# Will this change to a Trainium2 kernel pass its check?

The kernel runs 3 model parts in a row (bertl, olmo1, exaone) on the 8 cores of one Trainium2 chip. It is written with Tile and Bass and kept as a source tree under src/, which a build step joins into one file. The check builds it, runs it in the instruction-level simulator with the race detector on, and compares the outputs with a reference. The source before the change passes.

## The change

~~~diff
--- a/src/exaone/attend.py
+++ b/src/exaone/attend.py
@@ -4,22 +4,24 @@
 def turn(k):
     nc, t = k.nc, k.t
     pe, ve = k.pe[3], k.ve[3]
-    qT, qb = t["e_qT"], t["e_qb"]
+    qb = t["e_qb"][:].rearrange("p b c g -> p (b c g)")
     with k.section("e_turn") as ends:
         bank = k.bank[5][:].bitcast(BF)
         for g in range(5):
             ins = nc.tensor.transpose(bank[:, g * B : (g + 1) * B], t["e_qd"][:, g, :, :].rearrange("b d e -> b (d e)"), t["ident"][0:B, 0:B])
         pe.up(ins)
         after(nc.vector, pe)
-        ve.up(nc.vector.tensor_copy(qT[:], bank[:, 0 : 5 * B].rearrange("p (g b) -> p g b", g=5)))
-        after(nc.vector, ve)
-        ve.up(nc.vector.tensor_tensor(qb[:], t["eye16"][:].unsqueeze(3).to_broadcast([P, B, B, 4]), qT[:, 0:4, :].rearrange("p g b -> p b g").unsqueeze(1).to_broadcast([P, B, B, 4]), ALU.mult))
+        for g in range(4):
+            ve.up(nc.vector.tensor_copy(qb[:, g :: 4 * B + 4], bank[:, g * B : (g + 1) * B]))
+        ve.up(nc.vector.tensor_copy(t["e_kn"][:], bank[:, 4 * B : 5 * B]))
         end(ends, pe, t["e_qd"], t["ident"])
-        end(ends, ve, qT, qb, t["eye16"], k.bank[5])
+        end(ends, ve, t["e_kn"], t["e_qb"], k.bank[5])
+def clear(k):
+    k.nc.gpsimd.memset(k.t["e_qb"][:], 0.0)
 def scores(k):
     nc, t = k.nc, k.t
     pe, ve, ac = k.pe[3], k.ve[3], k.ac[3]
-    qT, qb, p, sm = t["e_qT"], t["e_qb"], t["e_p"], t["e_sm"]
+    kn, qb, p, sm = t["e_kn"], t["e_qb"], t["e_p"], t["e_sm"]
     best, total, new, inv = (sm[:, i : i + 1] for i in range(4))
     both, last = [k.bank[6], k.bank[7]], k.bank[4]
     with k.section("e_scores") as ends:
@@ -30,7 +32,7 @@
                 e = slice(par * 64, par * 64 + 64)
                 nc.tensor.matmul(both[par][0:64, :], qb[e, b, :, :].rearrange("p b g -> p (b g)"), t[f"e_kT{b // 4}"][e, b % 4, :], start=b == 0, stop=b == B - 1)
         for b in range(B):
-            ins = nc.tensor.matmul(last[0:64, 0:1], qb[0:64, b, :, :].rearrange("p b g -> p (b g)"), qT[0:64, 4, b : b + 1], start=b == 0, stop=b == B - 1)
+            ins = nc.tensor.matmul(last[0:64, 0:1], qb[0:64, b, :, :].rearrange("p b g -> p (b g)"), kn[0:64, b : b + 1], start=b == 0, stop=b == B - 1)
         pe.up(ins)
         after(nc.vector, pe)
         ve.up(nc.vector.tensor_reduce(best, both[0][0:64, :], X, ALU.max))
@@ -56,7 +58,7 @@
         ve.up(nc.vector.tensor_tensor(new, new, inv, ALU.mult))
         after(nc.vector, ve)
         ve.up(nc.vector.tensor_scalar(t["e_pnm"][:], t["own16"][:], new, None, ALU.mult))
-        end(ends, pe, qb, qT, *(t[f"e_kT{i}"] for i in range(4)))
+        end(ends, pe, qb, kn, *(t[f"e_kT{i}"] for i in range(4)))
         end(ends, ac, *both, last)
         end(ends, ve, p, sm, t["e_pnm"], t["own16"], last)
 def flip(k):
--- a/src/exaone/keys.py
+++ b/src/exaone/keys.py
@@ -3,7 +3,7 @@
 def run(k):
     nc, t = k.nc, k.t
     flipped, by_ve, by_ac = k.pe[0], k.ve[0], k.ac[0]
-    banks = [k.bank[i] for i in (7, 3, 4, 5)]
+    banks = [k.bank[i] for i in (4, 5, 6, 7)]
     with k.section("e_keys") as ends:
         for u in range(8):
             bank = banks[u % 4][:].bitcast(BF)
--- a/src/exaone/plan.py
+++ b/src/exaone/plan.py
@@ -1,9 +1,9 @@
 from src.common.arena import KB
 from src.common.base import BF, F32, P
 def table():
-    rows = [(f"e_kp{i}", (19 + 4 * i) * KB, (P, 4, 8, 64), BF, "b_up", "e_keys") for i in range(4)]
+    rows = [(f"e_kp{i}", (19 + 4 * i) * KB, (P, 4, 8, 64), BF, "o_ffnA", "e_keys") for i in range(4)]
     rows += [(f"e_kT{i}", (3 + 4 * i) * KB, (P, 4, 512), BF, "e_keys", "e_attend") for i in range(4)]
-    rows += [(f"e_vp{i}", (19 + 4 * i) * KB, (P, 4, 8, 64), BF, "o_ffnA", "e_mix") for i in range(4)]
+    rows += [(f"e_vp{i}", (19 + 4 * i) * KB, (P, 4, 8, 64), BF, "e_qkv", "e_mix") for i in range(4)]
     rows += [("e_w", 151 * KB, (P, 16, 384), BF, "o_ffnA", "e_qkv"), ("e_wo", 192 * KB, (P, 2, 2048), BF, "o_ffnA", "e_out")]
     rows += [("e_wg", 3 * KB, (P, 16, 512), BF, "e_flip", "e_ffn"), *((f"e_wu{i}", (151 + 4 * i if i < 3 else 19) * KB, (P, 4, 512), BF, "e_attend" if i < 3 else "o_upB", "e_ffn") for i in range(4))]
     rows += [("e_wd", 35 * KB, (P, 4, 2048), BF, "e_out", "e_close"), ("e_row", 83 * KB, (16, 2, P, 8), BF, "e_close", "e_close")]
@@ -11,8 +11,8 @@
     rows += [("e_gqk", 171 * KB, (16, 5, 64), BF, "o_closeA", "e_qkv"), ("e_cs", 171 * KB + 640, (16, 2, 32), BF, "o_closeA", "e_qkv")]
     rows += [("e_q", 180 * KB, (16, 5, 64), F32, "e_qkv", "e_qkv"), ("e_sq", 181 * KB + 256, (16, 5, 64), F32, "e_qkv", "e_qkv")]
     rows += [("e_qd", 182 * KB + 512, (16, 5, 2, 64), BF, "e_qkv", "e_attend"), ("e_rs", 166 * KB + 512, (16, 8), F32, "e_qkv", "e_qkv")]
-    rows += [("e_vn", 166 * KB + 544, (16, 64), BF, "e_qkv", "e_mix"), ("e_qT", 205 * KB, (P, 5, 16), BF, "e_attend", "e_attend")]
-    rows += [("e_qb", 200 * KB, (P, 16, 16, 4), BF, "e_attend", "e_attend"), ("e_p", 202 * KB, (64, 2, 4, P), BF, "e_attend", "e_flip")]
+    rows += [("e_vn", 166 * KB + 544, (16, 64), BF, "e_qkv", "e_mix"), ("e_kn", 205 * KB, (P, 16), BF, "e_attend", "e_attend")]
+    rows += [("e_qb", 200 * KB, (P, 16, 16, 4), BF, "o_ffnA", "e_attend"), ("e_p", 202 * KB, (64, 2, 4, P), BF, "e_attend", "e_flip")]
     rows += [("e_pT", 204 * KB, (P, 8, 64), BF, "e_flip", "e_mix"), ("e_sm", 166 * KB + 672, (64, 8), F32, "e_attend", "e_attend")]
     rows += [("e_pnm", 166 * KB + 704, (64, 16), BF, "e_attend", "e_flip"), ("e_pn", 166 * KB + 736, (16, 64), BF, "e_flip", "e_mix")]
     rows += [("e_mT", 166 * KB + 864, (P, 2, 16), BF, "e_mix", "e_out")]
--- a/src/olmo1/plan.py
+++ b/src/olmo1/plan.py
@@ -22,7 +22,7 @@
     rows += [(f"o_wu{i}", (67 + 4 * i) * KB, (P, 2, 1024), BF, "o_ffnA", "o_upB") for i in range(8)]
     rows += [(f"o_wd{j}", (99 + 4 * j) * KB, (P, 2048), BF, "o_ffnA", "o_downB") for j in range(8)]
     rows += [("o_gm", 175 * KB, (P, 512), BF, "o_attend", "o_out"), ("o_vec", 197 * KB, (4, 512), BF, "o_qkv", "o_out"), ("o_hid", 131 * KB, (P, 8, 256), BF, "o_ffnA", "o_downB")]
-    rows += [("o_u", 195 * KB, (P, 512), F32, "o_out", "e_keys")]
+    rows += [("o_u", 195 * KB, (P, 512), F32, "o_out", "o_out")]
     rows += [("o_sgA", 163 * KB, (P, 8, 256), BF, "o_ffnA", "o_ffnA")]
     rows += [("o_sg", 163 * KB, (P, 2, 256), BF, "o_closeA", "o_upB")]
     for i, n in enumerate("AB"):
--- a/src/schedule.py
+++ b/src/schedule.py
@@ -11,8 +11,8 @@
 from src.olmo1 import attend as o_attend, close as o_close, enter as o_enter, ffn as o_ffn, fold as o_fold, loads as o_loads, out as o_out
 from src.olmo1 import plan as o_plan, qkv as o_qkv, tables as o_tables
 from src.olmo1.config import PARTS
-LIFE = ["start", "b_flip", "b_qkv", "b_attend", "b_out", "b_up", "b_down", "b_close", "o_enter", "o_qkv", "o_attend", "o_out", "e_keys"]
-LIFE += ["o_ffnA", "o_closeA", "e_qkv", "e_attend", "e_flip", "e_mix", "o_upB", "e_out", "e_norm", "e_ffn", "o_downB", "o_closeB", "e_close", "end"]
+LIFE = ["start", "b_flip", "b_qkv", "b_attend", "b_out", "b_up", "b_down", "b_close", "o_enter", "o_qkv", "o_attend", "o_out"]
+LIFE += ["o_ffnA", "o_closeA", "e_keys", "e_qkv", "e_attend", "e_flip", "e_mix", "o_upB", "e_out", "e_norm", "e_ffn", "o_downB", "o_closeB", "e_close", "end"]
 def place(k, arena):
     for table in (consts.table("start", "end"), b_plan.table(), o_plan.table(), e_plan.table()):
         arena.place(table, LIFE)
@@ -47,8 +47,7 @@
         o_tables.run(k)
         bridge(k, 3, 10)
         o_loads.projections(k, "qk", gate=(k.pe[0], 1))
-        o_loads.output(k, 0, 4, piece=2048)
-        e_loads.past(k, "k", 0, 2)
+        o_loads.output(k, 0, 2)
         b_ffn.up(k, "A", 0)
         b_out.flip(k, "B", B)
         gather(m, 2, t["b_xgB0"][:], t["b_x1tB0"][:])
@@ -62,8 +61,7 @@
                 scatter(m, 2 * i + j, t[f"b_yg{c}"][:], t[f"b_yp{c}"][:])
             o_fold.run(k, "qk"[i])
     o_loads.projections(k, "v", gate=(k.pe[1], 1))
-    e_loads.past(k, "k", 2, 4)
-    o_loads.output(k, 4, 5)
+    o_loads.output(k, 2, 5)
     b_close.run(k, "A")
     with meeting(k, [t["o_ng0"], t["o_ng1"]]) as m:
         o_enter.run(k)
@@ -96,10 +94,12 @@
         for c in range(2):
             gather(m, c, t[f"o_hgA{c}"][:], t[f"o_htA{c}"][:])
         o_out.norm(k, "B")
-        e_keys.run(k)
+        bridge(k, 3, 10)
         o_loads.hidden(k, "u", range(8), gate=(k.pe[1], 1))
         o_loads.down(k)
+        e_loads.past(k, "k", 0, 4)
         e_loads.queries(k)
+        e_attend.clear(k)
         o_ffn.gates_begin(k, "A")
         o_out.flip(k, "B")
         o_ffn.gates(k, "A")
@@ -139,25 +139,25 @@
     with meeting(k, [t["e_xg"]], "e") as m:
         e_qkv.enter(k)
         gather(m, 0, t["e_xg"][:], t["e_xs"][:])
-    e_loads.past(k, "v", 0, 4, gate=(k.pe[0], 1))
+    e_keys.run(k)
     e_loads.tiles(k, "e_wo", "exaone_w_o")
-    o_ffn.gate_up(k, "B", 3, 6)
+    e_loads.past(k, "v", 0, 4)
+    o_ffn.gate_up(k, "B", 3, 4)
     e_qkv.run(k)
-    o_ffn.gate_up(k, "B", 6, 9)
-    bridge(k, 6, 8)
+    o_ffn.gate_up(k, "B", 4, 7)
     e_attend.turn(k)
-    bridge(k, 6, 4)
+    o_ffn.gate_up(k, "B", 7, 8)
     e_attend.scores(k)
     e_loads.tiles(k, "e_wg", "exaone_w_gate")
     e_loads.up(k, 0, 3)
-    o_ffn.gate_up(k, "B", 9, 13)
+    o_ffn.gate_up(k, "B", 8, 12)
     e_attend.flip(k)
     e_attend.mix(k)
     e_loads.up(k, 3, 4)
     with meeting(k, [t["e_parts0"]], "e") as m:
         e_out.partial(k, "a", "e_wo", 2, "e_mT")
         gather(m, 0, t["e_parts0"][:], t["e_part"][:])
-    o_ffn.gate_up(k, "B", 13, 16)
+    o_ffn.gate_up(k, "B", 12, 16)
     with meeting(k, [t["o_allA"]], "first_A") as m:
         send_rows(k, m, 0)
     e_loads.tiles(k, "e_wd", "exaone_w_down")
@@ -165,8 +165,9 @@
     with meeting(k, [t["o_yg0"]]) as m:
         o_ffn.down(k, "B", 0, 3)
         e_out.total(k, "a", "e_parts0")
+        o_ffn.down(k, "B", 3, 5)
         e_out.add_norm(k, "a", 16)
-        o_ffn.down(k, "B", 3, 8)
+        o_ffn.down(k, "B", 5, 8)
         scatter(m, 0, t["o_yg0"][:], t["o_yp0"][:])
     e_ffn.run(k)
     with meeting(k, [t["e_parts1"]], "e") as m:
~~~

## Review

The diff moves e_keys.run behind the e_xg meeting, changes its banks to 4, 5, 6, 7 and lets e_vp begin at e_qkv at the same 19 KB offsets as e_kp. This look, from the src/exaone/keys.py hunk, asks which engines write and read the banks, e_kp and e_kT, and which waits and end calls close the section.

~~~text
$ cat -n src/exaone/keys.py | sed -n '1,40p'
1	from src.common.base import BF, P
2	from src.common.order import end
3	def run(k):
4	    nc, t = k.nc, k.t
5	    flipped, by_ve, by_ac = k.pe[0], k.ve[0], k.ac[0]
6	    banks = [k.bank[i] for i in (7, 3, 4, 5)]
7	    with k.section("e_keys") as ends:
8	        for u in range(8):
9	            bank = banks[u % 4][:].bitcast(BF)
10	            if u >= 4:
11	                nc.tensor.wait_ge((by_ac if u % 2 else by_ve).sem, u // 2 - 1)
12	            for i in range(8):
13	                src = t[f"e_kp{u // 2}"][:, 2 * (u % 2) + i // 4, 2 * (i % 4) : 2 * (i % 4) + 2, :].rearrange("p c e -> p (c e)")
14	                ins = nc.tensor.transpose(bank[:, i * P : (i + 1) * P], src, t["ident"][:])
15	            flipped.up(ins)
16	            out = t[f"e_kT{u // 2}"][:, 2 * (u % 2) : 2 * (u % 2) + 2, :].rearrange("p b s -> p (b s)")
17	            if u % 2:
18	                nc.scalar.wait_ge(flipped.sem, u + 1)
19	                by_ac.up(nc.scalar.copy(out, bank))
20	            else:
21	                nc.vector.wait_ge(flipped.sem, u + 1)
22	                by_ve.up(nc.vector.tensor_copy(out, bank))
23	        end(ends, flipped, *(t[f"e_kp{i}"] for i in range(4)), t["ident"])
24	        end(ends, by_ve, *(t[f"e_kT{i}"] for i in range(4)), *banks)
25	        end(ends, by_ac, *(t[f"e_kT{i}"] for i in range(4)), *banks)
~~~

Lines 11, 18 and 21 of keys.py wait on counts of k.pe[0], k.ve[0] and k.ac[0] that are worked out from u; lines 23 to 25 hand counters and tiles to end. This look, from the names section, end and after, asks where these and the counters are defined in src/.

~~~text
$ grep -rnE 'def (section|end|after|up|gate|bridge|meeting|past|queries|place|free|start|begin|reset|clear|gather|scatter)\b|class |(\.pe|\.ve|\.ac)\b *=|\.bank *=|pe\[0\]|ve\[0\]|ac\[0\]' src
src/olmo1/tables.py:5:    pe, ve = k.pe[0], k.ve[0]
src/olmo1/ffn.py:25:    made, acted = k.pe[0], k.ac[0]
src/olmo1/ffn.py:41:    made, done = k.pe[0], k.ve[0]
src/olmo1/ffn.py:53:    made = {"g": k.pe[0], "u": k.pe[1]}
src/olmo1/ffn.py:54:    acted, done = k.ac[0], k.ve[0]
src/olmo1/qkv.py:8:    raw, out_v = k.ac[0], k.ac[1]
src/olmo1/qkv.py:9:    first, turned = k.ve[0], k.ve[1]
src/olmo1/out.py:6:    nc, t, made = k.nc, k.t, k.pe[0]
src/bertl/flip.py:11:    flipped, by_ve, by_ac = k.pe[0], k.ve[0], k.ac[0]
src/bertl/ffn.py:5:def up(k, name, chunk):
src/bertl/ffn.py:7:    made, done = k.pe[0], k.ac[0]
src/bertl/attend.py:80:        def queries(b):
src/bertl/out.py:6:    nc, t, made = k.nc, k.t, k.pe[0]
src/bertl/out.py:16:    nc, t, made = k.nc, k.t, k.pe[0]
src/schedule.py:16:def place(k, arena):
src/schedule.py:49:        o_loads.projections(k, "qk", gate=(k.pe[0], 1))
src/schedule.py:142:    e_loads.past(k, "v", 0, 4, gate=(k.pe[0], 1))
src/common/first.py:16:class Stores:
src/common/warm.py:8:def bridge(k, bank, n):
src/common/arena.py:4:class Arena:
src/common/arena.py:9:        k.bank = [nc.alloc_psum_tensor(f"bank{i}", [P, 512], F32) for i in range(8)]
src/common/arena.py:10:    def place(self, table, life):
src/common/stream.py:2:class Stream:
src/common/order.py:2:class Count:
src/common/order.py:5:    def up(self, ins, by=1):
src/common/order.py:9:class Kit:
src/common/order.py:17:    def section(self, name):
src/common/order.py:28:def end(ends, count, *tensors, at=None):
src/common/order.py:30:def after(engine, count):
src/common/rows.py:5:class Group:
src/common/exchange.py:4:def meeting(k, recvs, stream=None):
src/common/exchange.py:7:def scatter(cc, i, recv, send):
src/common/exchange.py:10:def gather(cc, i, recv, send):
src/common/softmax.py:2:class Softmax:
src/common/softmax.py:7:        self.exped, self.copied_act = k.ac[0], k.ac[2]
src/common/softmax.py:56:        lhs = self.inv[:, u, h : h + 1].to_broadcast([P, out.shape[0]])
src/exaone/loads.py:3:def past(k, n, lo, hi, gate=None):
src/exaone/loads.py:12:def queries(k):
src/exaone/loads.py:16:def up(k, lo, hi):
src/exaone/keys.py:5:    flipped, by_ve, by_ac = k.pe[0], k.ve[0], k.ac[0]
(43 lines in all)
~~~

The grep put section, end, after and Count in src/common/order.py, and the gated loads at schedule.py lines 49 and 142 on k.pe[0]. This look, from that listing, asks when counters are cleared, what a section end orders, and how counts and waits work.

~~~text
$ cat -n src/common/order.py | sed -n '1,45p'
1	from contextlib import contextmanager
2	class Count:
3	    def __init__(self, tc, name):
4	        self.sem, self.n, self.past = tc.alloc_semaphore(name), 0, 0
5	    def up(self, ins, by=1):
6	        ins.then_inc(self.sem, by)
7	        self.n += by
8	        return self.n
9	class Kit:
10	    def __init__(self, tc, ins, outs):
11	        self.tc, self.nc, self.ins, self.outs = tc, tc.nc, ins, outs
12	        for name, n in (("pe", 4), ("ac", 4), ("ve", 5), ("po", 3)):
13	            setattr(self, name, [Count(tc, f"{name}{i}") for i in range(n)])
14	        self.counts = [*self.pe, *self.ac, *self.ve, *self.po]
15	        self.t = {}
16	    @contextmanager
17	    def section(self, name):
18	        for c in self.counts:
19	            c.past, c.n = c.past + c.n, 0
20	        ends, done = [], {}
21	        with self.tc.tile_critical(name=name, done=done):
22	            yield ends
23	            for c in self.counts:
24	                if c.n:
25	                    done[c.sem, c.n] = []
26	            for c, n, tensors in ends:
27	                done.setdefault((c.sem, n), []).extend(x[:] for x in tensors)
28	def end(ends, count, *tensors, at=None):
29	    ends.append((count, count.n if at is None else at, tensors))
30	def after(engine, count):
31	    engine.wait_ge(count.sem, count.n)
~~~

The same grep put past and queries in src/exaone/loads.py; the change drops the gate of the v load at its call in src/schedule.py. This look, from the hunks of schedule.py on e_loads.past, asks which tiles, queue and gate each load uses.

~~~text
$ cat -n src/exaone/loads.py | sed -n '1,40p'
1	from src.common.base import P
2	from src.exaone.config import B
3	def past(k, n, lo, hi, gate=None):
4	    src = k.ins[f"exaone_{n}_past"][:, 0, :, :].rearrange("b (p c) e -> p b (c e)", p=P)
5	    k.stream.feed(f"e_{n}p{lo}", [(k.t[f"e_{n}p{i}"], [(k.t[f"e_{n}p{i}"][:].rearrange("p b c e -> p b (c e)"), src[:, 4 * i : 4 * i + 4])]) for i in range(lo, hi)], gate=gate)
6	def small(k):
7	    t, I = k.t, k.ins
8	    k.stream.feed("e_gqk", [(t["e_gqk"], [(t["e_gqk"][:, i, :], I["exaone_g_qn" if i < 4 else "exaone_g_kn"][:].partition_broadcast(B)) for i in range(5)])])
9	    k.stream.feed("e_cs", [(t["e_cs"], [(t["e_cs"][:, i, :], I[f"exaone_{n}"][0, :].partition_broadcast(B)) for i, n in enumerate(("cos", "sin"))])])
10	def tiles(k, name, src, gate=None):
11	    k.stream.feed(name, [(k.t[name], [(k.t[name][:], k.ins[src][:, :].rearrange("(k p) c -> p k c", p=P))])], gate=gate)
12	def queries(k):
13	    t = k.t
14	    parts = [(t["e_w"][:, :, c : c + m], k.ins[f"exaone_w_{n}"][:, :].rearrange("(k p) c -> p k c", p=P)) for n, c, m in (("q", 0, 256), ("k", 256, 64), ("v", 320, 64))]
15	    k.stream.feed("e_w", [(t["e_w"], parts)])
16	def up(k, lo, hi):
17	    src = k.ins["exaone_w_up"]
18	    k.stream.feed(f"e_wu{lo}", [(k.t[f"e_wu{i}"], [(k.t[f"e_wu{i}"][:], src[i * 512 : (i + 1) * 512, :].rearrange("(k p) c -> p k c", p=P))]) for i in range(lo, hi)])
~~~

The grep also put Stream in src/common/stream.py, likely what issues the loads. This look, from that listing, asks what a stream does with a gate and in what order its transfers wait.

~~~text
$ cat -n src/common/stream.py | sed -n '1,40p'
1	RING = 16
2	class Stream:
3	    def __init__(self, k):
4	        self.k, self.i = k, 0
5	        self.sems = [k.tc.alloc_semaphore(f"load{i}") for i in range(RING)]
6	    def feed(self, name, loads, queue=None, gate=None, piece=65536):
7	        nc = self.k.nc
8	        queue = queue or nc.sync
9	        for i in range(0, len(loads), RING):
10	            done = {}
11	            with self.k.tc.tile_critical(name=f"{name}{i}", done=done):
12	                if gate and not i:
13	                    queue.wait_ge(gate[0].sem, gate[0].past + gate[0].n + gate[1])
14	                for tensor, parts in loads[i : i + RING]:
15	                    sem = self.sems[self.i % RING]
16	                    self.i += 1
17	                    for dst, src in parts:
18	                        queue.dma_start(out=dst, in_=src, max_dma_last_dim=piece).then_inc(sem, 16)
19	                    done[sem, 16 * len(parts)] = [tensor[:]]
~~~

order.py rebases c.n per section; a section hands done counts to tile_critical, and stream.py shares a ring of 16 load semaphores. Open hazards: shared bytes of e_qb, e_kp and e_vp; banks 3 to 7 under e_keys and bridge; split gate_up and down; the lost e_vp gate and rotated ring; the e_qb memset order. This look, from the schedule.py hunks, asks what surrounds each moved step.

~~~text
$ cat -n src/schedule.py | sed -n '84,163p'
84	        for i, n in enumerate("AB"):
85	            to_first(k, m, i, y0[n][:, :, :], lambda r: [(y0[n][r, :, :], t[f"b_y0{n}"][:])])
86	    o_attend.run(k)
87	    with meeting(k, [t["o_got"]]) as m:
88	        scatter(m, 0, t["o_got"][:].rearrange("p r h c -> p r (h c)"), t["o_mix"][:].rearrange("p s h c -> p s (h c)"))
89	    o_out.spread(k)
90	    bridge(k, 7, 12)
91	    o_loads.hidden(k, "g", (1, 3, 5, 7), gate=(k.pe[1], 1), piece=512)
92	    o_out.project(k)
93	    with meeting(k, [t[f"o_hg{n}{c}"] for n in "AB" for c in range(2)]) as m:
94	        o_out.norm(k, "A")
95	        o_out.flip(k, "A")
96	        for c in range(2):
97	            gather(m, c, t[f"o_hgA{c}"][:], t[f"o_htA{c}"][:])
98	        o_out.norm(k, "B")
99	        e_keys.run(k)
100	        o_loads.hidden(k, "u", range(8), gate=(k.pe[1], 1))
101	        o_loads.down(k)
102	        e_loads.queries(k)
103	        o_ffn.gates_begin(k, "A")
104	        o_out.flip(k, "B")
105	        o_ffn.gates(k, "A")
106	        o_ffn.ups(k, "A")
107	        for c in range(2):
108	            gather(m, 2 + c, t[f"o_hgB{c}"][:], t[f"o_htB{c}"][:])
109	    for n, g in GROUPS:
110	        store_y0(k, g, 256 if n == "A" else 0, t[f"b_y0{n}"], y0[n])
111	    with meeting(k, [t[f"o_yg{i}"] for i in range(3)]) as m:
112	        for i, (lo, hi) in enumerate(((0, 8), (8, 12), (12, 16))):
113	            o_ffn.down(k, "A", lo, hi)
114	            scatter(m, i, t[f"o_yg{i}"][:], t[f"o_yp{i}"][:])
115	def store_y0(k, g, at, own, others):
116	    for q in range(g.parts):
117	        part, col = slice(q * g.tok, (q + 1) * g.tok), slice(q * g.width, (q + 1) * g.width)
118	        k.stores.put(k.outs[0][at : at + g.tok, col], own[part, :])
119	        rest = k.outs[0][at + g.tok : at + 8 * g.tok, col].rearrange("(r i) c -> r i c", i=g.tok)
120	        k.stores.put(rest, others[1:8, part, :])
121	def send_rows(k, m, i, part=None):
122	    name, rows = ("o_allA", slice(0, 128)) if part is None else (f"o_allB{part}", o_close.rows_of((part,)))
123	    to, src = k.t[name], o_close.target(k, "A" if part is None else "B", part)
124	    to_first(k, m, i, to[:], lambda r: [(to[rows, r, :], src[rows, :])])
125	def store_rows(k, name, part=None):
126	    for q in range(4) if part is None else PARTS[part]:
127	        rows = slice(32 * q, 32 * q + 32)
128	        dst = k.outs[1][:, q * 512 : q * 512 + 512].rearrange("(r n i) c -> n i r c", n=2, i=32)["AB".index(name)]
129	        if name == "A":
130	            k.stores.put(dst[:, 0, :], k.t["o_y1A"][rows, :])
131	            k.stores.put(dst[:, 1:8, :], k.t["o_allA"][rows, 1:8, :])
132	        else:
133	            k.stores.put(dst, k.t[f"o_allB{part}"][rows, :, :])
134	def group_b(k):
135	    t = k.t
136	    e_loads.small(k)
137	    o_ffn.gate_up(k, "B", 0, 3)
138	    o_close.run(k, "A", (0, 1, 2))
139	    with meeting(k, [t["e_xg"]], "e") as m:
140	        e_qkv.enter(k)
141	        gather(m, 0, t["e_xg"][:], t["e_xs"][:])
142	    e_loads.past(k, "v", 0, 4, gate=(k.pe[0], 1))
143	    e_loads.tiles(k, "e_wo", "exaone_w_o")
144	    o_ffn.gate_up(k, "B", 3, 6)
145	    e_qkv.run(k)
146	    o_ffn.gate_up(k, "B", 6, 9)
147	    bridge(k, 6, 8)
148	    e_attend.turn(k)
149	    bridge(k, 6, 4)
150	    e_attend.scores(k)
151	    e_loads.tiles(k, "e_wg", "exaone_w_gate")
152	    e_loads.up(k, 0, 3)
153	    o_ffn.gate_up(k, "B", 9, 13)
154	    e_attend.flip(k)
155	    e_attend.mix(k)
156	    e_loads.up(k, 3, 4)
157	    with meeting(k, [t["e_parts0"]], "e") as m:
158	        e_out.partial(k, "a", "e_wo", 2, "e_mT")
159	        gather(m, 0, t["e_parts0"][:], t["e_part"][:])
160	    o_ffn.gate_up(k, "B", 13, 16)
161	    with meeting(k, [t["o_allA"]], "first_A") as m:
162	        send_rows(k, m, 0)
163	    e_loads.tiles(k, "e_wd", "exaone_w_down")
~~~

The schedule lines showed e_keys moving from line 99 to line 142, after gate_up B 0 to 3, o_close and e_qkv.enter, before gate_up B 3; gate_up is cut elsewhere in the list. This look, from those o_ffn.gate_up calls and the split down, asks which banks and wait counts gate_up and down use and whether they depend on where a piece begins.

~~~text
$ cat -n src/olmo1/ffn.py | sed -n '1,80p'
1	from src.common import shares
2	from src.common.base import ACT, ALU, P
3	from src.common.order import after, end
4	from src.olmo1.config import part_of
5	TILES = [[(4 * q + 2 * c + b, b * P + q * 32) for q in range(4) for b in range(2)] for c in range(2)]
6	def step(k, name, n, j, bank, chunk, i):
7	    kt, at = TILES[chunk][i]
8	    w = k.t[f"o_w{n}{kt // 2}"][:, kt % 2, j * P : (j + 1) * P]
9	    return k.nc.tensor.matmul(bank[:, 0:256], w, k.t[f"o_hg{name}{chunk}"][:, :, at : at + 32], start=not chunk and not i, stop=bool(chunk) and i == 7)
10	def project(k, name, n, j, bank):
11	    for chunk in range(2):
12	        for i in range(8):
13	            ins = step(k, name, n, j, bank, chunk, i)
14	    return ins
15	def gates_begin(k, name):
16	    made = k.pe[1]
17	    with k.section(f"o_gates{name}0") as ends:
18	        made.up(step(k, name, "g", 0, k.bank[0], 0, 0))
19	        for i, j in [(i, j) for i in range(8) for j in range(4)][1:]:
20	            ins = step(k, name, "g", j, k.bank[j], 0, i)
21	        made.up(ins)
22	        end(ends, made, *(k.t[f"o_wg{i}"] for i in range(0, 8, 2)), k.t[f"o_hg{name}0"], *k.bank[0:4])
23	def gates(k, name):
24	    nc, t = k.nc, k.t
25	    made, acted = k.pe[0], k.ac[0]
26	    with k.section(f"o_gates{name}1") as ends:
27	        for j in range(8):
28	            if j >= 4:
29	                nc.tensor.wait_ge(acted.sem, j - 3)
30	                made.up(project(k, name, "g", j, k.bank[j % 4]))
31	            else:
32	                for i in range(8):
33	                    ins = step(k, name, "g", j, k.bank[j], 1, i)
34	                made.up(ins)
35	            nc.scalar.wait_ge(made.sem, j + 1)
36	            acted.up(nc.scalar.activation(t["o_sgA"][:, j, :], k.bank[j % 4][:, 0:256], ACT.Silu))
37	        end(ends, made, *(t[f"o_wg{i}"] for i in range(8)), t[f"o_hg{name}0"], t[f"o_hg{name}1"])
38	        end(ends, acted, t["o_sgA"], *k.bank[0:4])
39	def ups(k, name):
40	    nc, t = k.nc, k.t
41	    made, done = k.pe[0], k.ve[0]
42	    with k.section(f"o_ups{name}") as ends:
43	        for j in range(8):
44	            if j >= 4:
45	                nc.tensor.wait_ge(done.sem, j - 3)
46	            made.up(project(k, name, "u", j, k.bank[j % 4]))
47	            nc.vector.wait_ge(made.sem, j + 1)
48	            done.up(nc.vector.tensor_tensor(t["o_hid"][:, j, :], k.bank[j % 4][:, 0:256], t["o_sgA"][:, j, :], ALU.mult))
49	        end(ends, made, t[f"o_hg{name}0"], t[f"o_hg{name}1"], *(t[f"o_wu{i}"] for i in range(8)))
50	        end(ends, done, t["o_sgA"], t["o_hid"], *k.bank[0:4])
51	def gate_up(k, name, lo, hi):
52	    nc, t = k.nc, k.t
53	    made = {"g": k.pe[0], "u": k.pe[1]}
54	    acted, done = k.ac[0], k.ve[0]
55	    hid, sg = t["o_hid"], t["o_sg"]
56	    with k.section(f"o_up{name}{lo}") as ends:
57	        used = set()
58	        for u in range(lo, hi):
59	            j, n = u // 2, "gu"[u % 2]
60	            bank, free = k.bank[u % 4], (acted, done)[u % 2]
61	            if u - 4 >= lo:
62	                nc.tensor.wait_ge(free.sem, free.n - 1)
63	            made[n].up(project(k, name, n, j, bank))
64	            used.add((n, u % 4))
65	            if n == "g":
66	                after(nc.scalar, made["g"])
67	                if u - 3 >= lo:
68	                    nc.scalar.wait_ge(done.sem, done.n - 1)
69	                acted.up(nc.scalar.activation(sg[:, j % 2, :], bank[:, 0:256], ACT.Silu))
70	            else:
71	                after(nc.vector, made["u"])
72	                if u > lo:
73	                    after(nc.vector, acted)
74	                done.up(nc.vector.tensor_tensor(hid[:, j, :], bank[:, 0:256], sg[:, j % 2, :], ALU.mult))
75	        last = made["gu"[(hi - 1) % 2]]
76	        end(ends, last, t[f"o_hg{name}0"], t[f"o_hg{name}1"])
77	        for n in {n for n, _ in used}:
78	            end(ends, made[n], *(t[f"o_w{n}{i}"] for i in range(8)))
79	            end(ends, acted if n == "g" else done, sg, *(k.bank[b] for m, b in used if m == n))
80	        if done.n:
~~~

Lines 57 to 79 show that each section hands back the banks u % 4 that its units used. Still open: the ring of load semaphores under moved feeds, and what tile_critical waits for. This look, from stream.py line 11 and order.py line 21, asks what docs/ says on tile_critical and reused semaphores.

~~~text
$ grep -rnE 'tile_critical|done=|reuse|same semaphore' docs
(library or docs, not printed)
~~~

The grep pointed to docs/trainium-docs/programming-models/02-tile.md lines 118 to 172, where done values are said to count from the entry of the section, so that sections can share a semaphore. This look reads on there to ask which waits Tile adds at the entry of a section, and which ordering on a shared semaphore or on reused bytes stays with the kernel.

~~~text
$ cat -n docs/trainium-docs/programming-models/02-tile.md | sed -n '135,174p'
(library or docs, not printed)
~~~

Lines 147 to 157 of 02-tile.md settle the ring: with done=, this core's own increment of a listed semaphore is held back until the earlier section that lists it has reached its count, and tensors that alloc_sbuf_tensor_at puts on the same bytes with different names are ordered, between section bodies and at their borders, as if they were one tensor. A tile at 200 KB still needed when clear writes e_qb ahead of o_out.flip B stays open. This look, from the e_qb row, asks for the rows placed from 140 KB up.

~~~text
$ grep -rnE '(1[4-9][0-9]|20[0-9])( [+-] [^()]*\))? \* KB|raise|assert' src
src/olmo1/plan.py:6:    rows += [*((f"o_wf{n}", (163 + 4 * i) * KB, (P, 8, 256), BF, "b_out", "o_qkv") for i, n in enumerate("qkv")), ("o_fold", 127 * KB, (P, 4, 256), F32, "b_out", "o_enter")]
src/olmo1/plan.py:7:    rows += [(f"o_cs{i}", (179 + i) * KB, (P, 4, P), BF, "start", "b_flip") for i in range(2)]
src/olmo1/plan.py:8:    rows += [("vecs", 181 * KB, (48, P), BF, "start", "b_flip"), ("cols", 205 * KB + 512, (P, 48), F32, "b_flip", "end")]
src/olmo1/plan.py:9:    rows += [("o_cst", 193 * KB, (P, 2, 512), BF, "b_flip", "o_qkv")]
src/olmo1/plan.py:11:    rows += [(f"o_ng{i}", (175 + 4 * i) * KB, (P, 8, 256), BF, "o_enter", "o_qkv") for i in range(2)]
src/olmo1/plan.py:12:    rows += [("o_rope", 183 * KB, (P, 4, 512), BF, "o_qkv", "o_qkv")]
src/olmo1/plan.py:13:    rows += [(f"o_{n}{h}", (187 + 2 * h + i) * KB, (P, 512), BF, "o_qkv", "o_attend") for h in range(2) for i, n in enumerate("qk")]
src/olmo1/plan.py:14:    rows += [("o_v", 191 * KB, (P, 4, 256), BF, "o_qkv", "o_attend")]
src/olmo1/plan.py:15:    rows += [("o_p", 183 * KB, (P, 2, 2, 512), BF, "o_attend", "o_attend"), ("o_pT", 163 * KB, (P, 2, 2, 512), BF, "o_attend", "o_attend")]
src/olmo1/plan.py:16:    rows += [(f"o_r{h}", (195 + h) * KB, (P, 512), BF, "o_attend", "o_attend") for h in range(2)]
src/olmo1/plan.py:17:    rows += [("o_mix", 198 * KB, (P, 8, 2, 64), BF, "o_attend", "o_out"), ("o_got", 200 * KB, (P, 8, 2, 64), BF, "o_attend", "o_out")]
src/olmo1/plan.py:18:    rows += [("o_sm", 205 * KB + 704, (P, 2, 4), F32, "o_attend", "o_attend"), ("o_inv", 205 * KB + 736, (P, 4, 2), BF, "o_attend", "o_attend")]
src/olmo1/plan.py:19:    rows += [("o_st0", 205 * KB + 768, (P, 12), F32, "b_close", "o_enter")]
src/olmo1/plan.py:24:    rows += [("o_gm", 175 * KB, (P, 512), BF, "o_attend", "o_out"), ("o_vec", 197 * KB, (4, 512), BF, "o_qkv", "o_out"), ("o_hid", 131 * KB, (P, 8, 256), BF, "o_ffnA", "o_downB")]
src/olmo1/plan.py:25:    rows += [("o_u", 195 * KB, (P, 512), F32, "o_out", "e_keys")]
src/olmo1/plan.py:26:    rows += [("o_sgA", 163 * KB, (P, 8, 256), BF, "o_ffnA", "o_ffnA")]
src/olmo1/plan.py:27:    rows += [("o_sg", 163 * KB, (P, 2, 256), BF, "o_closeA", "o_upB")]
src/olmo1/plan.py:30:            (f"o_yd{n}", (202 + i) * KB, (P, 512), BF, "o_enter", "o_out"),
src/olmo1/plan.py:31:            (f"o_x1{n}", (167 + 2 * i) * KB, (P, 512), F32, "o_out", "o_close" + n),
src/olmo1/plan.py:32:            (f"o_h2{n}", (171 + i) * KB, (P, 512), BF, "o_out", "o_ffnA"),
src/olmo1/plan.py:33:            *((f"o_ht{n}{c}", (173 + i) * KB + 512 * c, (P, 256), BF, "o_out", "o_ffnA") for c in range(2)),
src/olmo1/plan.py:34:            *((f"o_hg{n}{c}", (176 + 8 * i + 4 * c) * KB, (P, 8, 256), BF, "o_out", "o_ffnA" if n == "A" else "o_upB") for c in range(2)),
src/olmo1/plan.py:35:            (f"o_st{n}", 205 * KB + 832 + 64 * i, (P, 12), F32, "o_out", "o_out"),
src/olmo1/plan.py:37:    rows += [("o_y1A", 164 * KB, (P, 512), BF, "o_closeA", "end"), ("o_allA", 51 * KB, (P, 8, 512), BF, "e_out", "end")]
src/olmo1/plan.py:40:        rows += [(f"o_yp{i}", (135 + at) * KB, (P, 8, n), BF, "o_ffnA", "o_closeB"), (f"o_yg{i}", (143 + at) * KB, (P, 8, n), BF, "o_ffnA", "o_closeB")]
src/bertl/plan.py:11:        rows += [(f"b_r{b}", 145 * KB + 512 + 768 * b, (P, 384), BF, "b_attend", "b_attend")]
src/bertl/plan.py:13:    rows += [("b_p", 133 * KB + 512, (P, 2, 2, 384), BF, "b_attend", "b_attend"), ("b_sm", 192 * KB + 512, (P, 2, 4), F32, "b_attend", "b_attend"), ("b_inv", 192 * KB + 544, (P, 6, 2), BF, "b_attend", "b_attend")]
src/bertl/plan.py:14:    rows += [(f"b_wo{i}", (147 + 4 * i) * KB, (P, 2, 1024), BF, "start", "b_out") for i in range(4)]
src/bertl/plan.py:16:        rows += [(f"b_{n}A", (183 + i) * KB, (P, 512), BF, "b_attend", "b_close"), (f"b_{n}B", 187 * KB + 512 * i, (P, 256), BF, "b_attend", "b_close")]
src/bertl/plan.py:18:    rows += [("b_xo", 189 * KB, (96, 1024), BF, "start", "b_out")]
src/bertl/plan.py:19:    rows += [(f"b_b{n}", 192 * KB + 32 * i, (P, 4 if n == "up" else 1), F32, "start", "b_down") for i, n in enumerate(("q", "k", "up"))]
src/bertl/plan.py:20:    rows += [("b_bv", 192 * KB + 256, (P, P), BF, "start", "b_attend")]
src/bertl/plan.py:21:    rows += [("b_mix", 199 * KB + 512, (P, 8, 96), BF, "b_attend", "b_out"), ("b_got", 201 * KB, (P, 8, 96), BF, "b_attend", "b_out")]
src/bertl/plan.py:31:            (f"b_y0{n}", 204 * KB + (0 if a else 1024), (P, g.width), BF, "b_close", "o_out"),
src/common/arena.py:3:SIZE = 207 * KB
src/common/arena.py:14:            assert at % 32 == 0 and at + size <= SIZE and a <= b, name
src/common/arena.py:16:                assert at >= hi or at + size <= lo or a > d or b < c, f"{name} meets {other}"
src/exaone/plan.py:7:    rows += [("e_w", 151 * KB, (P, 16, 384), BF, "o_ffnA", "e_qkv"), ("e_wo", 192 * KB, (P, 2, 2048), BF, "o_ffnA", "e_out")]
src/exaone/plan.py:8:    rows += [("e_wg", 3 * KB, (P, 16, 512), BF, "e_flip", "e_ffn"), *((f"e_wu{i}", (151 + 4 * i if i < 3 else 19) * KB, (P, 4, 512), BF, "e_attend" if i < 3 else "o_upB", "e_ffn") for i in range(4))]
src/exaone/plan.py:10:    rows += [("e_xs", 166 * KB, (P, 256), BF, "o_closeA", "e_qkv"), ("e_xg", 176 * KB, (P, 8, 256), BF, "o_closeA", "e_qkv")]
(54 lines in all)
~~~

At 200 KB the rows show o_got ending at o_out, and arena.py line 16 asserts that overlapping lives never share bytes, so placement likely holds. Open: a ring semaphore shared by feeds on different queues behind a gate, banks under e_keys, and down B 3 to 5 between total and add_norm. This look, from stream.py line 6 and the moved calls, asks for queues and high banks.

~~~text
$ grep -rnE 'queue=|nc\.(scalar|gpsimd|tensor|vector)\.dma_start|def (total|add_norm|down|partial|enter)\(|k\.bank\[([4-7i]|j \+|[a-z] \+|4 \+)|bank = |gpsimd\.memset|::' src
src/olmo1/tables.py:8:        bank, other = k.bank[5][:].bitcast(BF), k.bank[7][:].bitcast(BF)
src/olmo1/tables.py:21:        end(ends, ve, cst, t["cols"], k.bank[5], k.bank[7])
src/olmo1/close.py:12:    bank, rows = k.bank[7 if name == "A" else 4], rows_of(parts)
src/olmo1/enter.py:13:        rows.flip(k, [t["o_nt0"], t["o_nt1"]], n0[:], [k.bank[5], k.bank[6]], 512)
src/olmo1/enter.py:15:        end(ends, ve, y, n0, t["o_nt1"], t["o_st0"], k.bank[2], k.bank[5], k.bank[6], t["eps6"])
src/olmo1/ffn.py:82:def down(k, name, lo, hi):
src/olmo1/loads.py:4:    t, I, load = k.t, k.ins, k.nc.gpsimd.dma_start
src/olmo1/loads.py:22:def down(k, gate=None):
src/olmo1/attend.py:9:    nc, t, bank = k.nc, k.t, k.bank
src/olmo1/qkv.py:12:    qbank, sbank, vbank = [k.bank[i] for i in (0, 1, 4, 5)], [k.bank[i] for i in (6, 7)], [k.bank[i] for i in (2, 3)]
src/olmo1/out.py:11:            bank = k.bank[BANKS[name][0]]
src/olmo1/out.py:26:    bank, sbank = (k.bank[i] for i in BANKS[name][:2])
src/olmo1/out.py:39:    flips, outs = [k.bank[i] for i in BANKS[name][2:]], [t[f"o_ht{name}{c}"] for c in range(2)]
src/bertl/flip.py:5:        ins = k.nc.tensor.transpose(bank[:, kt * P : (kt + 1) * P], k.t[f"b_x{i}"][:, kt::8], k.t["ident"][:])
src/bertl/flip.py:14:            bank = k.bank[i][:].bitcast(BF)
src/bertl/close.py:8:    bank, sbank = (k.bank[i] for i in ((0, 1) if name == "A" else (3, 4)))
src/bertl/ffn.py:13:        return nc.tensor.matmul(k.bank[j][:, 0:n], t["b_wup"][:, kt, j::4], xg[:, :, at : at + g.tok], start=not chunk and not i, stop=last and i == len(tiles) - 1)
src/bertl/ffn.py:30:def down(k, name, chunk):
src/bertl/ffn.py:35:    shares.make(k, f"b_down{name}{chunk}", weights, [hid[:, j, :] for j in range(4)], (t["b_wdn"], hid), t[f"b_yp{name}{chunk}"], g.tok, k.bank[4:8])
src/bertl/loads.py:11:        k.nc.gpsimd.dma_start(out=t[f"b_b{n}"][:], in_=k.ins[f"bertl_b_{n}"][:].unsqueeze(1))
src/bertl/loads.py:12:    k.nc.gpsimd.dma_start(out=t["b_bv"][:], in_=k.ins["bertl_b_v"][:].partition_broadcast(P))
src/bertl/loads.py:13:    k.nc.gpsimd.dma_start(out=t["b_bup"][:], in_=k.ins["bertl_b_up"][:].rearrange("(p j) -> p j", p=P))
src/bertl/loads.py:25:            k.nc.gpsimd.dma_start(out=k.t[f"b_vec{n}"][:, i, :], in_=k.ins[f"bertl_{v}"][:].rearrange("(q c) -> q c", q=g.parts))
src/bertl/attend.py:17:    nc, t, bank = k.nc, k.t, k.bank
src/bertl/out.py:20:            bank = k.bank[BANKS[name][0]]
src/bertl/out.py:32:    bank, sbank = (k.bank[i] for i in BANKS[name][:2])
src/bertl/out.py:43:    flips, outs = [k.bank[i] for i in BANKS[name][2:]], [t[f"b_x1t{n}"] for n in CHUNKS[name]]
src/common/arena.py:9:        k.bank = [nc.alloc_psum_tensor(f"bank{i}", [P, 512], F32) for i in range(8)]
src/common/shares.py:9:            bank = banks[i % len(banks)]
src/common/shares.py:24:        end(ends, by_ac, out, *used[0::2])
src/common/shares.py:26:            end(ends, by_ve, out, *used[1::2])
src/common/stream.py:6:    def feed(self, name, loads, queue=None, gate=None, piece=65536):
src/common/consts.py:23:        nc.gpsimd.memset(t[name][:], value)
src/common/consts.py:36:        nc.gpsimd.memset(t[name][:, 0:1], 0.0)
src/common/consts.py:37:        nc.gpsimd.memset(t[name][:, 1:2], eps)
src/common/softmax.py:41:        bank = self.tbank[u % 2][:].bitcast(BF)
src/exaone/close.py:6:    pair = [k.bank[5], k.bank[1]]
src/exaone/ffn.py:7:    banks = {"g": k.bank[4], "u": k.bank[5]}
src/exaone/attend.py:9:        bank = k.bank[5][:].bitcast(BF)
src/exaone/attend.py:18:        end(ends, ve, qT, qb, t["eye16"], k.bank[5])
(56 lines in all)
~~~

The shown lines have queue= in the stream.py default alone, but 40 of 56 lines were printed, so later files stay open. Arena line 9 allocates the eight banks as PSUM tensors; o_close A uses bank 7. Also left is the piece 3 to 5 of down B between total and add_norm. This look, from ffn.py line 82, asks which banks, tiles and offsets down, shares.make, total and add_norm share.

~~~text
$ grep -rnE 'shares\.make|o_yp|add_norm|def total|def make|\(lo|lo ?[-*<]|\[parts|f"e_(total|sum|add|norm|x|y|h)|banks?\[(i|lo)' src
src/olmo1/close.py:8:    return slice(32 * PARTS[parts[0]][0], 32 * PARTS[parts[-1]][-1] + 32)
src/olmo1/plan.py:40:        rows += [(f"o_yp{i}", (135 + at) * KB, (P, 8, n), BF, "o_ffnA", "o_closeB"), (f"o_yg{i}", (143 + at) * KB, (P, 8, n), BF, "o_ffnA", "o_closeB")]
src/olmo1/ffn.py:58:        for u in range(lo, hi):
src/olmo1/ffn.py:84:    part, at = part_of(lo)
src/olmo1/ffn.py:85:    weights = [[w[:, c * P : (c + 1) * P] for w in wd] for c in range(lo, hi)]
src/olmo1/ffn.py:86:    out = t[f"o_yp{part}"][:].rearrange("p s (b c) -> p s b c", c=32)[:, :, at : at + hi - lo, :]
src/olmo1/ffn.py:87:    shares.make(k, f"o_down{name}{lo}", weights, [t["o_hid"][:, j, :] for j in range(8)], (t["o_hid"], *wd), t[f"o_yp{part}"], 32, k.bank[0:4], out)
src/olmo1/loads.py:14:    k.stream.feed(f"o_wo{lo}", [(k.t[f"o_wo{i}"], [(k.t[f"o_wo{i}"][:], wo[i * P : (i + 1) * P, :])]) for i in range(lo, hi)], gate=gate, piece=piece)
src/olmo1/qkv.py:12:    qbank, sbank, vbank = [k.bank[i] for i in (0, 1, 4, 5)], [k.bank[i] for i in (6, 7)], [k.bank[i] for i in (2, 3)]
src/olmo1/qkv.py:26:                    ins = nc.tensor.matmul(vbank[i][part, r // 2 * 256 : r // 2 * 256 + 256], t[f"o_ng{chunk}"][:, 4 * i + r, at : at + 64], t["o_wfv"][:, kt, :], start=first, stop=bool(chunk) and j == 3, skip_group_check=True)
src/olmo1/out.py:26:    bank, sbank = (k.bank[i] for i in BANKS[name][:2])
src/olmo1/out.py:39:    flips, outs = [k.bank[i] for i in BANKS[name][2:]], [t[f"o_ht{name}{c}"] for c in range(2)]
src/bertl/flip.py:14:            bank = k.bank[i][:].bitcast(BF)
src/bertl/close.py:8:    bank, sbank = (k.bank[i] for i in ((0, 1) if name == "A" else (3, 4)))
src/bertl/ffn.py:35:    shares.make(k, f"b_down{name}{chunk}", weights, [hid[:, j, :] for j in range(4)], (t["b_wdn"], hid), t[f"b_yp{name}{chunk}"], g.tok, k.bank[4:8])
src/bertl/out.py:32:    bank, sbank = (k.bank[i] for i in BANKS[name][:2])
src/bertl/out.py:43:    flips, outs = [k.bank[i] for i in BANKS[name][2:]], [t[f"b_x1t{n}"] for n in CHUNKS[name]]
src/schedule.py:112:        for i, (lo, hi) in enumerate(((0, 8), (8, 12), (12, 16))):
src/schedule.py:114:            scatter(m, i, t[f"o_yg{i}"][:], t[f"o_yp{i}"][:])
src/schedule.py:168:        e_out.add_norm(k, "a", 16)
src/schedule.py:170:        scatter(m, 0, t["o_yg0"][:], t["o_yp0"][:])
src/schedule.py:177:        scatter(m, 0, t["o_yg1"][:], t["o_yp1"][:])
src/schedule.py:180:        scatter(m, 1, t["o_yg2"][:], t["o_yp2"][:])
src/schedule.py:189:    e_out.add_norm(k, "m", 32)
src/common/shares.py:3:def make(k, name, weights, moving, tensors, out, tok, banks, to=None):
src/common/shares.py:9:            bank = banks[i % len(banks)]
src/common/stream.py:9:        for i in range(0, len(loads), RING):
src/common/consts.py:21:def make(nc, t):
src/common/vectors.py:5:    return k.nc.tensor.matmul(bank[:, 0:width], k.t[SEL[parts]][:], rows, start=False, stop=False, skip_group_check=True)
src/common/vectors.py:10:            bank, width = k.bank[banks[i % len(banks)]], dst.shape[1]
src/common/vectors.py:13:            made.up(nc.tensor.matmul(bank[:, 0:width], k.t[SEL[parts]][:], rows, start=True, stop=True))
src/common/vectors.py:17:            end(ends, made, src, k.t[SEL[parts]])
src/exaone/loads.py:5:    k.stream.feed(f"e_{n}p{lo}", [(k.t[f"e_{n}p{i}"], [(k.t[f"e_{n}p{i}"][:].rearrange("p b c e -> p b (c e)"), src[:, 4 * i : 4 * i + 4])]) for i in range(lo, hi)], gate=gate)
src/exaone/loads.py:18:    k.stream.feed(f"e_wu{lo}", [(k.t[f"e_wu{i}"], [(k.t[f"e_wu{i}"][:], src[i * 512 : (i + 1) * 512, :].rearrange("(k p) c -> p k c", p=P))]) for i in range(lo, hi)])
src/exaone/qkv.py:44:        for first, second, op, at in ((lo, hi, ALU.subtract, 0), (hi, lo, ALU.add, 32)):
src/exaone/out.py:17:def total(k, name, parts):
src/exaone/out.py:21:    with k.section(f"e_total_{name}") as ends:
src/exaone/out.py:23:            ins = nc.tensor.matmul(bank[:, 0:256], t["ident"][:], t[parts][:, r, :], start=r == 0, stop=r == 7)
src/exaone/out.py:29:        end(ends, pe, t["ident"], t[parts])
src/exaone/out.py:32:def add_norm(k, name, gain):
(42 lines in all)
~~~

The grep showed down taking part and offset from part_of(lo) at ffn.py lines 84 to 87 with banks 0 to 3, and shares.make indexing banks by the unit. It did not show the bank of e_out.total, which lines 17 to 29 of exaone/out.py sum with matmuls, nor its readers; that hazard stays open. Does the check bear out the forecast below?

## Verdict

1. The change moves the key load and e_keys, drops the e_vp gate, replaces the query mask by a memset and diagonal copies, and recuts gate_up and down. 2. e_kp to e_vp: the gate in stream.py line 13 delayed the queue. The tile order remains: keys.py line 23 lists e_kp, and 02-tile.md lines 153 to 154 order, at the borders of a section, such tensors on shared bytes with different names. The e_kp loads are traced before the e_vp loads, both for the sync queue. 3. Load ring: by 02-tile.md line 157 this core's own increment of a listed semaphore is held until the earlier section that lists it has reached its count, so rotated slots do not mix. 4. e_keys banks 4 to 7: keys.py lines 24 and 25 list them, and the waits of line 11 match the reader four units earlier. 5. e_qb at 200 KB: o_got ends at o_out, arena.py line 16 asserts disjoint lives, and aliases order the memset. The stride 4B + 4 is 68 with B 16, so each g reaches the diagonal. 6. gate_up: ffn.py lines 61, 67 and 72 test against lo; sg is listed at line 79. 7. down 3 to 5 takes its offset from lo at ffn.py lines 84 to 87. Open: the bank that total fills may be one of banks 0 to 3 and be read by add_norm after down; likely it is not. This weighs most, and the forecast remains a pass.

Forecast: passes.

## The check

~~~text
tile_stack_bertl_olmo1_exaone.py: 42 modules, 1691 lines
Relative error of output 0 in the simulator: 3.507e-03
Relative error of output 1 in the simulator: 6.203e-03
Relative error of output 2 in the simulator: 9.229e-03
1 passed
~~~

## What the pass rests on

The check printed a pass with relative errors up to 9.229e-03, so the forecast held, though that does not show why, and the bank of total was left open. This look, from the grep lines of exaone/out.py 17 to 32, asks which bank total fills and whether add_norm reads it after the down piece from 3 to 5.

~~~text
$ cat -n src/exaone/out.py | sed -n '1,55p'
1	from src.common.base import ACT, ALU, P, X
2	from src.common.order import after, end
3	from src.exaone.config import B, EPS
4	def partial(k, name, w, n, moving):
5	    nc, t = k.nc, k.t
6	    pe, ve = k.pe[3], k.ve[3]
7	    bank = k.bank[5]
8	    with k.section(f"e_partial_{name}") as ends:
9	        for c in range(16):
10	            for i in range(n):
11	                ins = nc.tensor.matmul(bank[:, c * B : (c + 1) * B], t[w][:, i, c * P : (c + 1) * P], t[moving][:, i, :], start=i == 0, stop=i == n - 1)
12	        pe.up(ins)
13	        after(nc.vector, pe)
14	        ve.up(nc.vector.tensor_copy(t["e_part"][:], bank[:, 0:256]))
15	        end(ends, pe, t[w], t[moving])
16	        end(ends, ve, t["e_part"], bank)
17	def total(k, name, parts):
18	    nc, t = k.nc, k.t
19	    pe, ve, ac = k.pe[3], k.ve[3], k.ac[3]
20	    bank = k.bank[6]
21	    with k.section(f"e_total_{name}") as ends:
22	        for r in range(8):
23	            ins = nc.tensor.matmul(bank[:, 0:256], t["ident"][:], t[parts][:, r, :], start=r == 0, stop=r == 7)
24	        pe.up(ins)
25	        after(nc.scalar, pe)
26	        ac.up(nc.scalar.activation(t["e_sq2"][:], bank[:, 0:256], ACT.Square))
27	        after(nc.vector, ac)
28	        ve.up(nc.vector.tensor_reduce(t["e_ss"][:, 0, :], t["e_sq2"][:].rearrange("p (c i) -> p i c", i=B), X, ALU.add))
29	        end(ends, pe, t["ident"], t[parts])
30	        end(ends, ac, bank)
31	        end(ends, ve, t["e_sq2"], t["e_ss"])
32	def add_norm(k, name, gain):
33	    nc, t = k.nc, k.t
34	    pe, ve, po = k.pe[3], k.ve[3], k.po[2]
35	    bank, small = k.bank[6], k.bank[7]
36	    ss, tmp, x1 = t["e_ss"], t["e_t"], t["e_x1"]
37	    with k.section(f"e_norm_{name}") as ends:
38	        pe.up(nc.tensor.matmul(small[:, 0:B], t["ones"][:], ss[:, 0, :], start=True, stop=True))
39	        after(nc.vector, pe)
40	        ve.up(nc.vector.tensor_scalar(ss[:, 1, :], small[:, 0:B], 1.0 / 2048, EPS, ALU.mult, ALU.add))
41	        after(nc.gpsimd, ve)
42	        po.up(nc.gpsimd.tensor_tensor(ss[:, 1, :], ss[:, 1, :], t["half"][:].to_broadcast([P, B]), ALU.pow))
43	        after(nc.vector, po)
44	        tmp3 = tmp[:].rearrange("p (c i) -> p c i", i=B)
45	        ve.up(nc.vector.tensor_tensor(tmp3, bank[:, 0:256].rearrange("p (c i) -> p c i", i=B), ss[:, 1, :].unsqueeze(1).to_broadcast([P, 16, B]), ALU.mult))
46	        after(nc.vector, ve)
47	        ve.up(nc.vector.tensor_tensor(tmp3, tmp3, t["cols"][:, gain : gain + 16].unsqueeze(2).to_broadcast([P, 16, B]), ALU.mult))
48	        after(nc.vector, ve)
49	        ve.up(nc.vector.tensor_tensor(x1[:], x1[:], tmp[:], ALU.add))
50	        after(nc.vector, ve)
51	        ve.up(nc.vector.tensor_copy(t["e_x1h"][:], x1[:]))
52	        end(ends, pe, t["ones"])
53	        end(ends, ve, bank, small, ss, tmp, x1, t["e_x1h"], t["cols"])
54	        end(ends, po, t["half"])
~~~

That look closed the bank question: total leaves its sum in bank 6 and add_norm reads bank 6 at line 45, while down uses banks 0 to 3. With the e_vp gate gone, the count under which keys.py line 23 lists e_kp is the remaining guard of the bytes at 19 KB. Does the kernel fail when that count is listed as 1?

Line 23 of src/exaone/keys.py tells Tile that PE has finished with e_kp0 to e_kp3 at the full count of k.pe[0], which is 8, one per unit. The ungated e_vp loads on the sync queue write the same bytes from 19 KB up and take their wait from that count. Listed at 1, the tiles count as free after the first unit, so the e_vp DMAs may write while the transposes of later units still read the keys. Nothing else read here orders the two, so the race detector should report a data race, RaceCondition.

~~~diff
--- a/src/exaone/keys.py
+++ b/src/exaone/keys.py
@@ -20,7 +20,7 @@
             else:
                 nc.vector.wait_ge(flipped.sem, u + 1)
                 by_ve.up(nc.vector.tensor_copy(out, bank))
-        end(ends, flipped, *(t[f"e_kp{i}"] for i in range(4)), t["ident"])
+        end(ends, flipped, *(t[f"e_kp{i}"] for i in range(4)), t["ident"], at=1)
         end(ends, by_ve, *(t[f"e_kT{i}"] for i in range(4)), *banks)
         end(ends, by_ac, *(t[f"e_kT{i}"] for i in range(4)), *banks)
 
~~~

The build accepts the kernel, and the run likely fails with a RaceCondition between an e_vp load and a PE transpose that reads e_kp on the shared bytes from 19 KB up.

~~~text
tile_stack_bertl_olmo1_exaone.py: 42 modules, 1691 lines
E   concourse.bass_interp.WorkerRaceCondition: Worker process crashed during simulation: 1 (exit code 1), 2 (exit code 1), 3 (exit code 1), 4 (exit code 1), 5 (exit code 1), 6 (exit code 1), 7 (exit code 1), 8 (exit code 1)
E   Worker 1 raised bass_rust.RaceCondition: Single-core race (core 0)
E   WRITE(timed_kernel/e_vp0_291) without proper synchronization with prior op READ(timed_kernel/e_kp0_283) which is PE instruction #1498, but this WRITE is only synchronized with PE instructions through #1497. The current op is SDMA packets on HWDGE queue of SP (qSPDynamicHW) engines 0,1,2,3,4,5,6,7,8,9,10,11,12,13,14,15 (#100 on engine 0).
E   Prior Instruction I-3401 :  PE Matmult wait:S[ve3]>=67 out=[dt.bfloat16@bank5_set:[[1024, 128], [1, 128]]] in=[dt.bfloat16@timed_kernel/ident_94_set:[[128, 128], [1, 128]], dt.bfloat16@timed_kernel/e_kp0_283_set+1024:[[2048, 128], [1, 128]]] start_tensor_calc=True stop_tensor_calc=True is_transpose=True tile_size=(128, 128) tile_position=(0, 0)  layer=timed_kernel
E   Current Instruction I-3485 :  SP DMACopy wait:S[pe0]>=54 out=[dt.bfloat16@timed_kernel/e_vp0_291_set:[[2048, 128], [512, 4], [1, 512]]] in=[dt.bfloat16@exaone_v_past_set:[[512, 128], [65536, 4], [1, 512]]] queue=qSPDynamicHW mode=Copy oob_is_err=True cce_op=AluOpType.bypass single_packet=False ant_dge_precooked=True  update:S[load3]+=16 layer=timed_kernel
E   Prior READ AP: PhysicalAccessPattern(ap=[[2048, 128], [1, 128]], offset=1024, dtype=dt.bfloat16, dynamic_ap_info=None, memref='timed_kernel/e_kp0_283', memsetref='timed_kernel/e_kp0_283_set', shape_register=None, bass_ap=None)
E   Current WRITE AP: PhysicalAccessPattern(ap=[[2048, 128], [512, 4], [1, 512]], offset=0, dtype=dt.bfloat16, dynamic_ap_info=None, memref='timed_kernel/e_vp0_291', memsetref='timed_kernel/e_vp0_291_set', shape_register=None, bass_ap=None)
E   Shadow view of prior READ:1986
E   Shadow view of current WRITE:1643
E   Prior Instruction Traceback:
E     File "test_sim_stack_bertl_olmo1_exaone.py", line 1161, in test_tile_stack_bertl_olmo1_exaone
E       _rtest()
E     File "test_sim_stack_bertl_olmo1_exaone.py", line 867, in test_tile_stack_bertl_olmo1_exaone
E       _ret = tile_stack_bertl_olmo1_exaone_kernel(tc, ins, outs)
E     File "src/main.py:22, in tile_stack_bertl_olmo1_exaone_kernel
E       schedule__run(k)
E     File "src/schedule.py:23, in schedule__run
E       schedule__group_b(k)
E     File "src/schedule.py:142, in schedule__group_b
E       exaone_keys__run(k)
E     File "src/exaone/keys.py:14, in exaone_keys__run
E       ins = nc.tensor.transpose(bank[:, i * common_base__P : (i + 1) * common_base__P], src, t["ident"][:])
E   Current Instruction Traceback:
E     File "test_sim_stack_bertl_olmo1_exaone.py", line 1161, in test_tile_stack_bertl_olmo1_exaone
E       _rtest()
E     File "test_sim_stack_bertl_olmo1_exaone.py", line 867, in test_tile_stack_bertl_olmo1_exaone
E       _ret = tile_stack_bertl_olmo1_exaone_kernel(tc, ins, outs)
E     File "src/main.py:22, in tile_stack_bertl_olmo1_exaone_kernel
E       schedule__run(k)
E     File "src/schedule.py:23, in schedule__run
E       schedule__group_b(k)
E     File "src/schedule.py:144, in schedule__group_b
E       exaone_loads__past(k, "v", 0, 4)
E     File "src/exaone/loads.py:5, in exaone_loads__past
E       k.stream.feed(f"e_{n}p{lo}", [(k.t[f"e_{n}p{i}"], [(k.t[f"e_{n}p{i}"][:].rearrange("p b c e -> p b (c e)"), src[:, 4 * i : 4 * i + 4])]) for i in range(lo, hi)], gate=gate)
E     File "src/common/stream.py:18, in feed
E       queue.dma_start(out=dst, in_=src, max_dma_last_dim=piece).then_inc(sem, 16)
E   caused by RuntimeError: in instruction I-3485: OpDebugInfo(OpDebugInfoData { op_name: None, tensorizer_id: None, filename: Some("tile_stack_bertl_olmo1_exaone.py"), lineno: Some(88), bass_funcname: Some("common_stream__Stream.feed"), kernel_name: Some("test_tile_stack_bertl_olmo1_exaone:timed_kernel"), 
E   (The other workers' errors are in this exception's `raised`, and on stderr.)
1 failed
~~~

## Why

The changed kernel drops the gate from the e_vp load, and e_vp0 to e_vp3 lie on the bytes of e_kp0 to e_kp3 from 19 KB up. Line 23 of src/exaone/keys.py lists the e_kp tiles at the full count of k.pe[0], 8 for the section. With that count the check passed. With the count listed as 1, worker 1 raised RaceCondition: the e_vp0 write, a DMA of SP waiting for pe0 >= 54, was not synchronized with a PE transpose reading e_kp0. The runs do not isolate the moved banks, the load ring, the e_qb memset or the recut gate_up and down pieces. In these runs, listing e_kp at the count of its last transposes held, and listing it at the count of the first unit failed.

Read before the verdict: src/exaone/keys.py:1-40, src/common/order.py:1-45, src/exaone/loads.py:1-40, src/common/stream.py:1-40, src/schedule.py:84-163, src/olmo1/ffn.py:1-80, docs/trainium-docs/programming-models/02-tile.md:135-174.
